# Will this change to a Trainium2 kernel pass its check?

The kernel runs 3 model parts in a row (qwen306, citri, f5) on the 8 cores of one Trainium2 chip. It is written with Tile and Bass and kept as a source tree under src/, which a build step joins into one file. The check builds it, runs it in the instruction-level simulator with the race detector on, and compares the outputs with a reference. The source before the change passes.

## The change

~~~diff
--- a/src/citri/gate.py
+++ b/src/citri/gate.py
@@ -11,7 +11,7 @@
     with Section(k, f"citri_gate{b}") as s:
         total = m = s.dve(nc.vector.tensor_reduce(out=t["pool"][:], in_=t["parts"][:].rearrange("p r f -> p f r"), axis=AX.X, op=ALU.add))
         s.sp.need(m)
-        k.stream.pump(s, fill)
+        k.stream.pump(s, fill, gentle=True)
         s.dve.need(m)
         m = s.dve(nc.vector.scalar_tensor_tensor(out=t["pool16"][:], in0=t["pool"][:], scalar=1.0 / POSITIONS, in1=c.span(f"b_down{b}"), op0=ALU.mult, op1=ALU.add))
         half = s.dve(nc.vector.tensor_scalar(out=t["lsh"][:, b, :], in0=c.span(f"ls{b}"), scalar1=0.5, scalar2=None, op0=ALU.mult))
--- a/src/citri/mix.py
+++ b/src/citri/mix.py
@@ -28,7 +28,7 @@
             warm(k, s, WARM["halo"], 4)
             s.pe.need(own)
             s.sp.need(own)
-            k.stream.pump(s, fill)
+            k.stream.pump(s, fill, gentle=True)
         u = []
         for i in range(CT):
             acc = part3(ar.bank(i // 3))[:, i % 3, :]
--- a/src/common/attend.py
+++ b/src/common/attend.py
@@ -49,16 +49,10 @@
         s.act.need(self.mixed[t])
         self.out[t] = self.collect(t, acc)
     def behind(self, t, h):
-        if h == 0:
-            if 0 <= t - 1 < len(self.keys):
-                self.normalize(t - 1)
-            if 0 <= t - 2 < len(self.keys):
-                self.bring(t - 2)
-        else:
-            if 0 <= t - 1 < len(self.keys):
-                self.turn(t - 1)
-            if 0 <= t - 2 < len(self.keys):
-                self.values(t - 2)
+        if t > 0:
+            self.turn(t - 1) if h else self.normalize(t - 1)
+        if t > 1:
+            self.values(t - 2) if h else self.bring(t - 2)
     def run(self):
         n = len(self.keys)
         for u in range(2 * n):
@@ -68,9 +62,12 @@
             self.softmax(u)
             self.behind(u // 2, u % 2)
             yield u
-        for t in (n, n + 1):
-            for h in range(2):
-                self.behind(t, h)
+        self.normalize(n - 1)
+        self.bring(n - 2)
+        self.values(n - 2)
+        self.turn(n - 1)
+        self.bring(n - 1)
+        self.values(n - 1)
         ar, last = self.k.arena, n - 1
         self.s.ends_at(self.turned[last], self.prob, self.k.consts.ident)
         self.s.ends_at(self.mixed[last], self.probT, self.v)
--- a/src/common/stream.py
+++ b/src/common/stream.py
@@ -1,6 +1,8 @@
 from src.common.arena import BF16, P, RING
 from src.common.order import Section
 SEMS = 12
+PIECE = 1024
+FLIGHT = 2
 class Item:
     def __init__(self, name, cols, parts):
         self.name, self.cols, self.parts = name, cols, parts
@@ -22,10 +24,11 @@
     def overwritten(self, item):
         end = item.at + 2 * item.cols
         return [o for o in self.order[: self.order.index(item)] if o.at < end and item.at < o.at + 2 * o.cols]
-    def fill(self, last, *after):
+    def fill(self, last, gentle=False):
         with Section(self.kit, f"stream_{last}") as s:
-            self.pump(s, last)
-    def pump(self, s, last, engines=()):
+            self.pump(s, last, gentle=gentle)
+    def pump(self, s, last, engines=(), gentle=False):
+        flight = []
         while self.issued < len(self.order):
             item = self.order[self.issued]
             self.issued += 1
@@ -34,7 +37,13 @@
                 if before.freed[0] is s:
                     s.sp.need(before.freed[1])
             for j, (view, src) in enumerate(item.parts):
-                item.mark = s.dma(item.sem, view(item.t), src, engines[j] if engines else None)
+                dst = view(item.t)
+                step = max(1, PIECE // dst.shape[-1]) if gentle and len(dst.shape) == 3 else dst.shape[1]
+                for c in range(0, dst.shape[1], step):
+                    s.sp.need(flight[-FLIGHT] if len(flight) >= FLIGHT else None)
+                    item.mark = s.dma(item.sem, dst[:, c : min(c + step, dst.shape[1])], src[:, c : min(c + step, dst.shape[1])], engines[j] if engines else None)
+                    if gentle:
+                        flight.append(item.mark)
             item.section = s
             s.ends_at(item.mark, item.t)
             if item.name == last:
--- a/src/f5/attention.py
+++ b/src/f5/attention.py
@@ -17,7 +17,7 @@
         nc.scalar.preload_act_table(ACT.Exp)
         s.ends_at(marks[0], f["hS"])
         s.ends_at(marks[-1], f["xb"], k.t["y1T"], f["mb"], f["nrm"], f["mod"], f["mod1"])
-def qkv(k, s, fill):
+def qkv(k, s):
     nc, f, c, ar = k.nc, k.f, k.consts, k.arena
     item, loaded = k.stream.use(s, "fqkv")
     warm(k, s, WARM["gather"], 7)
@@ -28,9 +28,6 @@
         for kk in range(KT):
             m = nc.tensor.matmul(ar.bank(j), w[:, kk, 128 * j : 128 * j + 128], f["hA"][:, :, kk, :], start=kk == 0, stop=kk == KT - 1)
         last = s.pe(m)
-        if j == 0:
-            s.sp.need(last)
-            k.stream.pump(s, fill)
         s.act.need(last)
         biased.append(s.act(nc.scalar.activation(f["qb"][:, j, :], ar.bank(j), ACT.Identity, bias=bias, scale=scale)))
     out = []
@@ -54,10 +51,10 @@
     s.ends_at(v, f["qb"])
     s.ends_at(out[1], f["t1"], f["t2"], f["turn"], f["cosT"], f["sinT"], f["bk8"], c.cols[2])
     return out[1], v
-def attention(k, fill):
+def attention(k):
     nc, f = k.nc, k.f
     with Section(k, "f5_attention") as s:
-        ready = qkv(k, s, fill)
+        ready = qkv(k, s)
         def scores(u, acc):
             i, h = u // 2, 64 * (u % 2)
             s.pe.need(*ready)
--- a/src/qwen306/attention.py
+++ b/src/qwen306/attention.py
@@ -1,7 +1,8 @@
 from src.common.attend import Attention
 from src.common.order import Section
-from src.qwen306.config import A_TILES, B_TILES, TILES
+from src.qwen306.config import A_TILES, B_TILES
 from src.qwen306.qkv import STEPS, Qkv
+ORDER = (0, 1, 2, 3, 7, 6, 5, 4)
 EARLY = 4
 def place_of(q, i):
     if i in A_TILES:
@@ -14,26 +15,26 @@
     with Section(k, "qwen_attention") as s:
         x = Qkv(k, s)
         def scores(u, acc):
-            i, h = u // 2, u % 2
+            i, h = ORDER[u // 2], u % 2
             n = 128 * (i + 1)
             for c0 in range(0, n, 512):
                 c1 = min(c0 + 512, n)
                 nc.tensor.matmul(acc[:, c0:c1], q["qkT"][:, h, 128 * i : 128 * i + 128], q["qkT"][:, 2, c0:c1], start=True, stop=c1 < n)
             return nc.tensor.matmul(acc[:, n - 128 : n], c.ident[:], c.mask[:], start=False, stop=True)
         def collect(t, acc):
-            dst, ns = place_of(q, t)
+            dst, ns = place_of(q, ORDER[t])
             return s.act(nc.scalar.copy(dst, acc.rearrange("p (h s t) -> p s h t", h=2, s=ns)))
         def room(u):
-            keys = x.ev_r[u // 2]
+            keys = x.ev_r[ORDER[u // 2]]
             if u < 2 * EARLY:
                 return ar.bank(7 * (u % 2)), (keys, a.exp.get(u - 2), x.ev_t[7])
             return ar.psum[u % 2], (keys, a.exp.get(u - 2), a.exp.get(u - 3), x.ev_r[7], x.ev_q[7])
-        a = Attention(k, s, [i + 1 for i in range(TILES)], q, 64, scores, collect, room, lambda u: u < 2 * EARLY or 7 in x.ev_r)
+        a = Attention(k, s, [i + 1 for i in ORDER], q, 64, scores, collect, room, lambda u: u < 2 * EARLY or 7 in x.ev_r)
         units = a.run()
         for t in range(STEPS):
-            x.step(t)
             if t >= STEPS - EARLY:
                 next(units), next(units)
+            x.step(t)
         for _ in units:
             pass
         x.close()
--- a/src/qwen306/qkv.py
+++ b/src/qwen306/qkv.py
@@ -3,7 +3,7 @@
 from src.qwen306.plan import QKV
 ALU, ACT = mybir.AluOpType, mybir.ActivationFunctionType
 STEPS = TILES + 5
-TURN_X, TURN_HEADS, PROJECT = 0, 1, 2
+TURN_X, TURN_HEADS, PROJECT = (0, 7), 1, (2, 3)
 class Qkv:
     def __init__(self, k, s):
         self.k, self.s, st = k, s, k.q["stat"]
@@ -12,10 +12,10 @@
         self.item, _ = k.stream.use(s, "wqkv")
         self.pe_t, self.ev_t, self.pe_q, self.ev_q, self.roped, self.pe_r, self.ev_r, self.rstd, self.sums, self.ee = ({} for _ in range(10))
     def step(self, t):
+        if t < TILES:
+            self.turn_x(t)
         if t == 1:
             self.scale_weights()
-        if t < TILES:
-            self.turn_x(t)
         if t == 3:
             self.rope_tables()
         if 3 <= t < TILES + 3:
@@ -26,8 +26,8 @@
             self.turn_heads(t - 5)
     def turn_x(self, i):
         nc, q, s = self.k.nc, self.k.q, self.s
-        bank = self.k.arena.bank16(TURN_X)
-        s.pe.need(self.ev_t.get(i - 1))
+        bank = self.k.arena.bank16(TURN_X[i % 2])
+        s.pe.need(self.ev_t.get(i - 2))
         for kk in range(KT):
             m = nc.tensor.transpose(bank[:, 128 * kk : 128 * kk + 128], q[f"xin{i}"][:, kk::8], self.k.consts.ident[:])
         self.pe_t[i] = s.pe(m)
@@ -62,7 +62,7 @@
         s.ends_at(self.tables, q["gain"], q["cos"], q["sin"])
     def project(self, i):
         nc, q, s = self.k.nc, self.k.q, self.s
-        acc = self.k.arena.bank(PROJECT + i % 2)
+        acc = self.k.arena.bank(PROJECT[i % 2])
         s.pe.need(self.scaled, self.ev_t[i], self.ev_q.get(i - 2))
         for name, at, n in QKV:
             s.pe.need(self.scaled_v if name == "v" else None)
--- a/src/schedule.py
+++ b/src/schedule.py
@@ -42,13 +42,13 @@
         halo.edges(k)
         halo.gather(k, x)
 def citri(k):
-    mix(k, 0, "cdown12")
-    citri_gate.gate(k, 0, "fup1")
+    mix(k, 0, "fwo0")
+    citri_gate.gate(k, 0, "fup3")
     qmlp.collect(k)
     qmlp.store(k)
     mix(k, 1, None)
     modulation(k)
-    citri_gate.gate(k, 1, "fup3")
+    citri_gate.gate(k, 1, "fdown3")
 def f5(k):
     f = k.f
     with exchange(k, f["hA"][:]) as x:
@@ -56,7 +56,7 @@
         x.all_gather(f["hA"][:].rearrange("p r k t -> p r (k t)"), f["hS"][:].rearrange("p k t -> p (k t)"), "R p f -> S p R f")
     citri_gate.turn_out(k)
     with exchange(k, f["mA"][:]) as x:
-        f5_attention.attention(k, "fdown3")
+        f5_attention.attention(k)
         x.all_to_all([(f["mA"][:], f["mS"][:])], "R p S t -> S p R t")
     citri_gate.store(k)
     with exchange(k, f["y2all"][:], stream="out") as x:
~~~

## Review

The diff splits gentle stream transfers into pieces with a flight list in src/common/stream.py and moves fills in src/schedule.py. In src/common/stream.py, how is an item placed, which semaphore does it take, and what orders a new transfer after the item it overwrites?

~~~text
$ cat -n src/common/stream.py | sed -n '1,70p'
1	from src.common.arena import BF16, P, RING
2	from src.common.order import Section
3	SEMS = 12
4	class Item:
5	    def __init__(self, name, cols, parts):
6	        self.name, self.cols, self.parts = name, cols, parts
7	        self.at = self.t = self.sem = self.mark = self.section = self.freed = None
8	class Stream:
9	    def __init__(self, kit):
10	        self.kit = kit
11	        self.sems = [kit.tc.alloc_semaphore(f"ring{i}") for i in range(SEMS)]
12	        self.items, self.order, self.issued, self.head = {}, [], 0, 0
13	    def plan(self, loads):
14	        for name, cols, parts in loads:
15	            self.items[name] = item = Item(name, cols, parts)
16	            if self.head + 2 * cols > RING:
17	                self.head = 0
18	            item.at, item.sem = self.head, self.sems[len(self.order) % SEMS]
19	            item.t = self.kit.arena.at(f"w_{name}", [P, cols], BF16, item.at)
20	            self.head += (2 * cols + 31) // 32 * 32
21	            self.order.append(item)
22	    def overwritten(self, item):
23	        end = item.at + 2 * item.cols
24	        return [o for o in self.order[: self.order.index(item)] if o.at < end and item.at < o.at + 2 * o.cols]
25	    def fill(self, last, *after):
26	        with Section(self.kit, f"stream_{last}") as s:
27	            self.pump(s, last)
28	    def pump(self, s, last, engines=()):
29	        while self.issued < len(self.order):
30	            item = self.order[self.issued]
31	            self.issued += 1
32	            for before in self.overwritten(item):
33	                assert before.freed, f"{item.name} would overwrite {before.name}, still in use"
34	                if before.freed[0] is s:
35	                    s.sp.need(before.freed[1])
36	            for j, (view, src) in enumerate(item.parts):
37	                item.mark = s.dma(item.sem, view(item.t), src, engines[j] if engines else None)
38	            item.section = s
39	            s.ends_at(item.mark, item.t)
40	            if item.name == last:
41	                return item
42	    def use(self, s, name):
43	        item = self.items[name]
44	        assert item.section is not None, f"{name} is not loaded yet"
45	        return item, (item.mark if item.section is s else None)
46	    def free(self, s, name, mark):
47	        self.items[name].freed = (s, mark)
48	        s.ends_at(mark, self.items[name].t)
~~~

The old plan places items in a ring and assigns a ring semaphore by index modulo SEMS = 12; the old pump waits with s.sp.need only when the earlier item was freed in the same Section. Marks come from s.dma of the Section imported from src/common/order.py. How does that file count, wait on and order dma marks, and what does need(None) do?

~~~text
$ cat -n src/common/order.py | sed -n '1,80p'
1	from typing import NamedTuple
2	class Mark(NamedTuple):
3	    lane: object
4	    n: int
5	class Lane:
6	    def __init__(self, engine, sem):
7	        self.engine, self.sem, self.n, self.seen = engine, sem, 0, {}
8	    def __call__(self, inst):
9	        inst.then_inc(self.sem, 1)
10	        self.n += 1
11	        return Mark(self, self.n)
12	    def need(self, *marks):
13	        for m in marks:
14	            if m is not None and self.seen.get(m.lane, 0) < m.n:
15	                self.engine.wait_ge(m.lane.sem, m.n)
16	                self.seen[m.lane] = m.n
17	class Section:
18	    def __init__(self, kit, name):
19	        self.kit, self.name, nc = kit, name, kit.nc
20	        self.pe = Lane(nc.tensor, kit.sems["pe"])
21	        self.act = Lane(nc.scalar, kit.sems["act"])
22	        self.dve = Lane(nc.vector, kit.sems["dve"])
23	        self.pool = Lane(nc.gpsimd, kit.sems["pool"])
24	        self.sp = Lane(nc.sync, kit.sems["sp"])
25	        self.dmas, self.ends, self.done = {}, {}, {}
26	    def __enter__(self):
27	        self.guard = self.kit.tc.tile_critical(name=self.name, done=self.done)
28	        self.guard.__enter__()
29	        return self
30	    def dma(self, sem, out, in_, engine=None):
31	        lane = self.dmas.setdefault(id(sem), Lane(None, sem))
32	        (engine or self.kit.nc.sync).dma_start(out=out, in_=in_).then_inc(sem, 16)
33	        lane.n += 16
34	        return Mark(lane, lane.n)
35	    def ends_at(self, mark, *tensors):
36	        for t in tensors:
37	            self.ends[id(t)] = (t, mark)
38	    def __exit__(self, *exc):
39	        if exc[0] is None:
40	            for t, mark in self.ends.values():
41	                self.done.setdefault((mark.lane.sem, mark.n), []).append(t[:])
42	            for lane in (self.pe, self.act, self.dve, self.pool, self.sp, *self.dmas.values()):
43	                if lane.n:
44	                    self.done.setdefault((lane.sem, lane.n), [])
45	        return self.guard.__exit__(*exc)
~~~

Answer: each dma adds 16 to its item's semaphore, Section lanes count from zero, and need skips None. Hazards: a wait on the second-last piece while the last piece increments the same ring semaphore; sync blocked by those waits; moved fills overwriting items not yet freed; PSUM banks in the reworked attention. Which pages or sources state the rule for a wait that several increments can meet?

~~~text
$ grep -rnE '(semaphore race|[Ss]emaphore.*(race|ambig|order|in flight|partial)|(race|ambig).*[Ss]emaphore)' docs
(library or docs, not printed)
~~~

The grep pointed to docs/trainium-docs/engines/05-dma-engines.md lines 131 and 147: hardware rings spread one transfer over up to 16 engines, and those that take part finish independently and each add one to the semaphore. With FLIGHT = 2, a gentle pump would wait on a piece while its successor has been issued. Does the section around these lines let that wait count when transfers share a ring, or name it a fault?

~~~text
$ cat -n docs/trainium-docs/engines/05-dma-engines.md | sed -n '126,182p'
(library or docs, not printed)
~~~

Answer: line 152 of docs/trainium-docs/engines/05-dma-engines.md says that with two transfers in flight on one semaphore, a wait for the first count can pass through the second transfer's early increments. The gentle pump appears to make that shape whenever an item has three pieces. Where does the simulator's race detector decide whether a wait may be met by different increments?

~~~text
$ grep -rnE '([Ss]emaphore ?[Rr]ace|SemaphoreRace|AmbiguousWait|sem_race|race_detect\w*)' lib/concourse
(library or docs, not printed)
~~~

The grep pointed to lib/concourse/race_detector.pyi line 42, a SemaphoreRace class derived from RaceCondition. The page said the two-in-flight wait may pass early; it did not show what the detector rejects. Does that stub say when SemaphoreRace is raised, and whether transfers issued by one engine in order on one semaphore are exempt?

~~~text
$ cat -n lib/concourse/race_detector.pyi | sed -n '1,75p'
(library or docs, not printed)
~~~

Answer: the stub declares SemaphoreRace and gives no condition for it, so the page's line 152 remains the rule that was read. The next condition is how many pieces an item makes: pieces follow dst.shape and PIECE. Where in src/ are the loads passed to plan listed, with their views and column counts, and where are pump, fill and free called?

~~~text
$ grep -rnE '(stream\.(plan|pump|fill|free|use)\(|"(cdown|fqkv|fwo|fup|fdown)|f"(cdown|cup|fwo|fup|fdown)|def (part3|LOADS|loads|weights))' src
src/citri/mix.py:31:            k.stream.pump(s, fill)
src/citri/mix.py:72:            item, loaded = k.stream.use(s, f"cup{b}{g}")
src/citri/mix.py:93:        downs = [k.stream.use(s, f"cdown{b}{j}") for j in range(3)]
src/citri/mix.py:111:            k.stream.free(s, f"cup{b}{j}", gelu[j])
src/citri/mix.py:112:            k.stream.free(s, f"cdown{b}{j}", last)
src/citri/gate.py:14:        k.stream.pump(s, fill)
src/citri/gate.py:18:        w, _ = k.stream.use(s, f"cse{b}")
src/citri/gate.py:45:        k.stream.free(s, f"cse{b}", last)
src/citri/plan.py:33:def loads(ins):
src/citri/plan.py:41:            out.append((f"cup{b}{j}", 3072, [(cut(6), rows(ins[f"citri_w_up{b}"][:, 512 * j : 512 * (j + 1)]))]))
src/citri/plan.py:43:            out.append((f"cdown{b}{j}", 3072, [(cut(4), rows(ins[f"citri_w_down{b}"][512 * j : 512 * (j + 1), :]))]))
src/schedule.py:19:        k.stream.plan(loads(k.ins))
src/schedule.py:29:    k.stream.fill("cup01")
src/schedule.py:34:        k.stream.fill("cup02")
src/schedule.py:38:    k.stream.fill("cse0")
src/schedule.py:45:    mix(k, 0, "cdown12")
src/schedule.py:46:    citri_gate.gate(k, 0, "fup1")
src/schedule.py:51:    citri_gate.gate(k, 1, "fup3")
src/schedule.py:59:        f5_attention.attention(k, "fdown3")
src/qwen306/start.py:14:        k.stream.pump(s, "wqkv", (nc.sync, nc.scalar, nc.scalar))
src/qwen306/start.py:35:    k.stream.fill("wo3")
src/qwen306/mlp.py:17:            item, loaded = k.stream.use(s, f"{w}{j}")
src/qwen306/mlp.py:27:                k.stream.free(s, f"{w}{j}", done[-1])
src/qwen306/mlp.py:39:    item = [k.stream.use(s, f"down{j}") for j in range(GROUPS)]
src/qwen306/mlp.py:89:            k.stream.free(s, f"down{j}", last)
src/qwen306/plan.py:44:def loads(ins):
src/qwen306/qkv.py:12:        self.item, _ = k.stream.use(s, "wqkv")
src/qwen306/qkv.py:112:        self.k.stream.free(s, "wqkv", self.pe_q[7])
src/qwen306/oproj.py:22:    need = [k.stream.use(s, f"wo{j}") for j in range(4)]
src/qwen306/oproj.py:48:        k.stream.free(s, f"wo{j}", heads)
src/f5/mlp.py:12:        wo = [k.stream.use(s, f"fwo{j}") for j in range(2)]
src/f5/mlp.py:29:            k.stream.free(s, f"fwo{j}", last)
src/f5/mlp.py:39:                item, loaded = k.stream.use(s, f"fup{2 * g + i // 4}")
src/f5/mlp.py:51:        downs = [k.stream.use(s, f"fdown{j}") for j in range(4)]
src/f5/mlp.py:68:            k.stream.free(s, f"fup{j}", up)
src/f5/mlp.py:69:            k.stream.free(s, f"fdown{j}", last)
src/f5/setup.py:50:            item, loaded = k.stream.use(s, f"fmod{i // 3}")
src/f5/setup.py:59:            k.stream.free(s, f"fmod{j}", last)
src/f5/plan.py:45:def loads(ins):
src/f5/plan.py:51:    out.append(("fqkv", 3072, [(cut(8, 128 * j, 128 * (j + 1)), rows(ins[f"f5_w_{n}"])) for j, n in enumerate("qkv")]))
(46 lines in all)
~~~

Answer: loads are built in src/citri/plan.py, src/f5/plan.py and src/qwen306/plan.py and planned at src/schedule.py:19; a cup item has 3072 columns and one part. Hazards of pieces and of ring overlap both need sizes. What shape do cut and rows give, and how large is RING?

~~~text
$ grep -rnE '(out\.append|out \+=|out = \[|return (out|\[)|def (cut|rows|loads|view)|RING|rearrange\("\(|lambda t|loads\(|from src.*loads)' src
src/citri/gate.py:67:                nc.sync.dma_start(out=rows.rearrange("(r t) d -> t r d", t=n), in_=all8[slot : slot + n])
src/citri/plan.py:33:def loads(ins):
src/citri/plan.py:34:    def cut(k):
src/citri/plan.py:35:        return lambda t: t[:, 0:3072].rearrange("p (k n) -> p k n", k=k)
src/citri/plan.py:36:    def rows(w):
src/citri/plan.py:37:        return w.rearrange("(k p) n -> p k n", p=P)
src/citri/plan.py:38:    out = []
src/citri/plan.py:41:            out.append((f"cup{b}{j}", 3072, [(cut(6), rows(ins[f"citri_w_up{b}"][:, 512 * j : 512 * (j + 1)]))]))
src/citri/plan.py:43:            out.append((f"cdown{b}{j}", 3072, [(cut(4), rows(ins[f"citri_w_down{b}"][512 * j : 512 * (j + 1), :]))]))
src/citri/plan.py:44:        out.append((f"cse{b}", 1344, [
src/citri/plan.py:45:            (lambda t: t[:, 0:576].rearrange("p (k n) -> p k n", k=6), rows(ins[f"citri_w_sq{b}"])),
src/citri/plan.py:46:            (lambda t: t[0:96, 576:1344], ins[f"citri_w_ex{b}"][:, :]),
src/citri/plan.py:48:    return out
src/schedule.py:19:        k.stream.plan(loads(k.ins))
src/qwen306/start.py:12:        ga = s.dma(k.loads[9], q["ga16"][:], ins["qwen306_g_a"].rearrange("(p k) -> p k", k=8), nc.scalar)
src/qwen306/start.py:17:        load = lambda sem, out, src: s.dma(k.loads[sem], out, src.rearrange("(i p) f -> p i f", p=128))
src/qwen306/mlp.py:71:            out = []
src/qwen306/mlp.py:74:                out.append(s.act(nc.scalar.copy(flat(q["partS"][:, 4 * b : 4 * b + 4, :]), ar.bank(4 + b))))
src/qwen306/mlp.py:112:            nc.sync.dma_start(out=out[384 + 64 * r0 : 384 + 64 * r1, :].rearrange("(r t) d -> t r d", t=64), in_=all8[0:64])
src/qwen306/mlp.py:115:                nc.sync.dma_start(out=rows.rearrange("(r t) d -> t r d", t=16), in_=all8[64 + 16 * j : 80 + 16 * j])
src/qwen306/plan.py:44:def loads(ins):
src/qwen306/plan.py:45:    def cut(k):
src/qwen306/plan.py:46:        return lambda t: t[:].rearrange("p (k n) -> p k n", k=k)
src/qwen306/plan.py:47:    def rows(w):
src/qwen306/plan.py:48:        return w.rearrange("(k p) n -> p k n", p=P)
src/qwen306/plan.py:49:    block = lambda at, n: lambda t: t[:, 8 * at : 8 * (at + n)].rearrange("p (k n) -> p k n", k=8)
src/qwen306/plan.py:50:    out = [("wqkv", 4096, [(block(at, n), ins[f"qwen306_w_{w}"].rearrange("(p k) n -> p k n", k=8)) for w, at, n in QKV])]
src/qwen306/plan.py:52:        out.append((f"wo{j}", 4096, [(cut(4), rows(ins["qwen306_w_o"][512 * j : 512 * (j + 1), :]))]))
src/qwen306/plan.py:55:            out.append((f"{w}{j}", 4096, [(cut(8), rows(ins[f"qwen306_w_{w}"][:, 512 * j : 512 * (j + 1)]))]))
src/qwen306/plan.py:57:        out.append((f"down{j}", 4096, [(cut(4), rows(ins["qwen306_w_down"][512 * j : 512 * (j + 1), :]))]))
src/qwen306/plan.py:58:    return out
src/common/arena.py:4:RING = 126 * 1024
src/common/arena.py:5:KEEP = RING
src/common/stream.py:1:from src.common.arena import BF16, P, RING
src/common/stream.py:16:            if self.head + 2 * cols > RING:
src/common/stream.py:24:        return [o for o in self.order[: self.order.index(item)] if o.at < end and item.at < o.at + 2 * o.cols]
src/common/consts.py:49:            mark = s.dma(sem, self.rows[page][r : r + n, 0:width], flat.rearrange("(r f) -> r f", f=width), engine)
src/build.py:40:    return out
src/build.py:152:        return [x.decode() for x in lines]
src/build.py:194:        out.append(f"# ---- {name}")
(57 lines in all)
~~~

Answer: cut gives cup items six rows of 512 and cdown items four rows; RING is 126 * 1024 bytes. PIECE over 512 makes two rows a piece, three pieces per cup item. The longer fills still may reach an item not yet freed. In src/schedule.py, in which order are loads planned and in which order do mix and gate run?

~~~text
$ cat -n src/schedule.py | sed -n '10,75p'
10	from src.f5.setup import modulation
11	from src.qwen306 import mlp as qmlp
12	from src.qwen306 import plan as qplan
13	from src.qwen306.attention import attention
14	from src.qwen306.oproj import own_x
15	from src.qwen306.start import start, turn_vectors, vectors
16	def plans(k):
17	    k.q, k.t, k.f = k.arena.plan(qplan.TABLE, "q"), k.arena.plan(cplan.TABLE, "c"), k.arena.plan(fplan.TABLE, "f") | k.arena.plan(fplan.KEPT, "f", KEEP)
18	    for loads in (qplan.loads, cplan.loads, fplan.loads):
19	        k.stream.plan(loads(k.ins))
20	def run(k):
21	    plans(k)
22	    qwen(k)
23	    citri(k)
24	    f5(k)
25	def qwen(k):
26	    q = k.q
27	    start(k)
28	    own_x(k)
29	    k.stream.fill("cup01")
30	    vectors(k)
31	    halves = [tuple(q[n][:, h].rearrange("p r h t -> p r (h t)") for n in ("mixA", "mixS")) for h in range(2)]
32	    with exchange(k, q["mixA"][:]) as x:
33	        attention(k)
34	        k.stream.fill("cup02")
35	        x.all_to_all(halves, "R p S f -> S p R f")
36	    turn_vectors(k)
37	    qmlp.own_pass(k)
38	    k.stream.fill("cse0")
39	    qmlp.partner_pass(k)
40	    with exchange(k, k.t["eA"][:]) as x:
41	        qmlp.finish(k)
42	        halo.edges(k)
43	        halo.gather(k, x)
44	def citri(k):
45	    mix(k, 0, "cdown12")
46	    citri_gate.gate(k, 0, "fup1")
47	    qmlp.collect(k)
48	    qmlp.store(k)
49	    mix(k, 1, None)
50	    modulation(k)
51	    citri_gate.gate(k, 1, "fup3")
52	def f5(k):
53	    f = k.f
54	    with exchange(k, f["hA"][:]) as x:
55	        f5_attention.enter(k)
56	        x.all_gather(f["hA"][:].rearrange("p r k t -> p r (k t)"), f["hS"][:].rearrange("p k t -> p (k t)"), "R p f -> S p R f")
57	    citri_gate.turn_out(k)
58	    with exchange(k, f["mA"][:]) as x:
59	        f5_attention.attention(k, "fdown3")
60	        x.all_to_all([(f["mA"][:], f["mS"][:])], "R p S t -> S p R t")
61	    citri_gate.store(k)
62	    with exchange(k, f["y2all"][:], stream="out") as x:
63	        f5_mlp.mlp(k)
64	        x.to_zero(f["y2all"][:], f["y2n"][:])
65	    f5_mlp.store(k)
~~~

Of the f5 items, the greps printed only the size of fqkv. The ring overlap of the moved fills fwo0, fup3 and fdown3 depends on these sizes. In src/f5/plan.py, what column counts, part shapes and order do fmod, fqkv, fwo, fup and fdown have?

~~~text
$ cat -n src/f5/plan.py | sed -n '36,68p'
36	    "mA": (50304, [P, 8, 64], BF16),
37	    "x2": (51328, [P, 8, 64], F32),
38	    "h2": (66816, [P, 8, 64], BF16),
39	    "hid": (67840, [P, 16, 64], BF16),
40	    "y2T": (69888, [P, 8, 64], BF16),
41	    "x16": (71168, [P, 8, 64], BF16),
42	    "y2n": (19456, [P, 512], BF16),
43	    "y2all": (24416, [P, 8, 512], BF16),
44	}
45	def loads(ins):
46	    def cut(k, a=0, b=None):
47	        return lambda t: t[:].rearrange("p (k n) -> p k n", k=k)[:, :, a:b]
48	    def rows(w):
49	        return w.rearrange("(k p) n -> p k n", p=P)
50	    out = [(f"fmod{j}", 3072, [(cut(8), rows(ins["f5_w_mod"][:, 384 * j : 384 * (j + 1)]))]) for j in range(2)]
51	    out.append(("fqkv", 3072, [(cut(8, 128 * j, 128 * (j + 1)), rows(ins[f"f5_w_{n}"])) for j, n in enumerate("qkv")]))
52	    out += [(f"fwo{j}", 4096, [(cut(4), rows(ins["f5_w_o"][512 * j : 512 * (j + 1), :]))]) for j in range(2)]
53	    out += [(f"fup{j}", 4096, [(cut(8), rows(ins["f5_w_up"][:, 512 * j : 512 * (j + 1)]))]) for j in range(4)]
54	    out += [(f"fdown{j}", 4096, [(cut(4), rows(ins["f5_w_down"][512 * j : 512 * (j + 1), :]))]) for j in range(4)]
55	    return out
~~~

Answer: cup12, cdown10 and fmod items follow cse0 in the plan; mix 0 runs before gate 0, gate 0 before mix 1 and gate 1. fdown items have four rows of 1024. The PSUM hazard is open: TURN_X now alternates banks 0 and 7, while ev_t[7] is the only ev_t mark that room waits on. In src/qwen306/qkv.py, which engine evicts tile 6 and tile 7?

~~~text
$ cat -n src/qwen306/qkv.py | sed -n '14,80p'
14	    def step(self, t):
15	        if t == 1:
16	            self.scale_weights()
17	        if t < TILES:
18	            self.turn_x(t)
19	        if t == 3:
20	            self.rope_tables()
21	        if 3 <= t < TILES + 3:
22	            self.project(t - 3)
23	        if 4 <= t < TILES + 4:
24	            self.norm(t - 4)
25	        if t >= 5:
26	            self.turn_heads(t - 5)
27	    def turn_x(self, i):
28	        nc, q, s = self.k.nc, self.k.q, self.s
29	        bank = self.k.arena.bank16(TURN_X)
30	        s.pe.need(self.ev_t.get(i - 1))
31	        for kk in range(KT):
32	            m = nc.tensor.transpose(bank[:, 128 * kk : 128 * kk + 128], q[f"xin{i}"][:, kk::8], self.k.consts.ident[:])
33	        self.pe_t[i] = s.pe(m)
34	        s.dve.need(self.pe_t[i], self.pe_q.get(i - 4))
35	        self.ev_t[i] = s.dve(nc.vector.tensor_copy(q["xT"][:, i % 4].rearrange("p k n -> p (k n)"), bank))
36	        s.act.need(self.rstd.get(i - 1))
37	        a = s.act(nc.scalar.activation(q["junkx"][:], q[f"xin{i}"][:], ACT.Square, accum_out=self.ssx[:, i : i + 1]))
38	        col = lambda ap: ap[:, i : i + 1]
39	        s.pool.need(a)
40	        a = s.pool(nc.gpsimd.tensor_scalar(out=col(self.ex), in0=col(self.ssx), scalar1=1.0 / D, scalar2=EPS, op0=ALU.mult, op1=ALU.add))
41	        s.pool.need(a)
42	        self.ee[i] = s.pool(nc.gpsimd.tensor_scalar(out=col(self.eex), in0=col(self.ex), scalar1=EPS, scalar2=None, op0=ALU.mult))
43	        self.rstd[i] = s.pool(nc.gpsimd.tensor_tensor(out=col(self.rx), in0=col(self.ex), in1=self.k.consts.minus_half[:], op=ALU.pow))
44	    def scale_weights(self):
45	        nc, q, s = self.k.nc, self.k.q, self.s
46	        for name, at, n in QKV:
47	            for kk in range(KT):
48	                w, g = self.item.t[:, 8 * at + n * kk : 8 * at + n * kk + n], q["ga"][:, kk : kk + 1]
49	                if name == "v":
50	                    self.scaled_v = s.act(nc.scalar.activation(w, w, ACT.Copy, scale=g))
51	                else:
52	                    self.scaled = s.dve(nc.vector.tensor_scalar(out=w, in0=w, scalar1=g, scalar2=None, op0=ALU.mult))
53	        s.ends_at(self.scaled, q["ga"])
54	    def rope_tables(self):
55	        nc, q, s = self.k.nc, self.k.q, self.s
56	        for kind in range(2):
57	            wide = lambda e: q["gain"][:, 128 * kind + e : 128 * kind + e + 64].unsqueeze(1).to_broadcast([128, 8, 64])
58	            for e in (0, 64):
59	                nc.vector.tensor_tensor(out=q["ropeA"][:, :, kind, e : e + 64], in0=q["cos"][:], in1=wide(e), op=ALU.mult)
60	            nc.vector.scalar_tensor_tensor(out=q["ropeB"][:, :, kind, 0:64], in0=q["sin"][:], scalar=-1.0, in1=wide(64), op0=ALU.mult, op1=ALU.mult)
61	            self.tables = s.dve(nc.vector.tensor_tensor(out=q["ropeB"][:, :, kind, 64:128], in0=q["sin"][:], in1=wide(0), op=ALU.mult))
62	        s.ends_at(self.tables, q["gain"], q["cos"], q["sin"])
63	    def project(self, i):
64	        nc, q, s = self.k.nc, self.k.q, self.s
65	        acc = self.k.arena.bank(PROJECT + i % 2)
66	        s.pe.need(self.scaled, self.ev_t[i], self.ev_q.get(i - 2))
67	        for name, at, n in QKV:
68	            s.pe.need(self.scaled_v if name == "v" else None)
69	            for kk in range(KT):
70	                m = nc.tensor.matmul(acc[:, at : at + n], q["xT"][:, i % 4, kk, :], self.item.t[:, 8 * at + n * kk : 8 * at + n * kk + n], start=kk == 0, stop=kk == KT - 1)
71	        self.pe_q[i] = s.pe(m)
72	        s.act.need(self.pe_q[i], self.roped.get(i - 2), self.ev_q.get(i - 2))
73	        s.act(nc.scalar.copy(q["qk"][:, i % 2, :], acc[:, 0:384]))
74	        for h in range(3):
75	            self.sums[i] = s.act(nc.scalar.activation(q["junk"][:, i % 2, 128 * h : 128 * h + 128], acc[:, 128 * h : 128 * h + 128], ACT.Square, accum_out=self.ssh[:, i, h : h + 1]))
76	        s.act.need(self.rstd[i])
77	        self.ev_q[i] = s.act(nc.scalar.activation(q["V"][:, i, :], acc[:, 384:512], ACT.Identity, scale=self.rx[:, i : i + 1]))
78	    def norm(self, i):
79	        nc, q, s = self.k.nc, self.k.q, self.s
80	        s.dve.need(self.sums[i], self.ee[i])
~~~

Answer: line 35 evicts every turned tile on DVE, so ev_t[7] covers the earlier evictions and bank 0 stays ordered. Left open is the attention order: EARLY units before step and the flattened tail. In src/common/attend.py, which waits guard turn, bring and values, and what happens when ahead(8) is false at unit 7?

~~~text
$ cat -n src/common/attend.py | sed -n '6,80p'
6	        self.emit, self.collect, self.room, self.ahead = scores, collect, room or self.pairs, ahead
7	        self.rows = RowStats(self.stat[:, stats:], 2 * len(keys))
8	        self.score, self.exp, self.norm, self.turned, self.back, self.mixed, self.out, self.acc = ({} for _ in range(8))
9	    def p(self, u):
10	        return self.prob[:, u // 2 % 2, u % 2, 0 : 128 * self.keys[u // 2]]
11	    def pairs(self, u):
12	        return self.k.arena.psum[u % 2], (self.exp.get(u - 2),)
13	    def scores(self, u):
14	        self.acc[u], ready = self.room(u)
15	        self.s.pe.need(*ready)
16	        self.score[u] = self.s.pe(self.emit(u, self.acc[u]))
17	    def softmax(self, u):
18	        acc = self.acc[u][:, 0 : 128 * self.keys[u // 2]]
19	        self.exp[u] = exp_rows(self.k, self.s, self.rows, u, acc, self.p(u), self.score[u], self.turned.get(u // 2 - 2))
20	    def normalize(self, t):
21	        self.norm[t] = normalize(self.k, self.s, self.rows, 2 * t, [self.p(2 * t), self.p(2 * t + 1)], [self.exp[2 * t], self.exp[2 * t + 1]])
22	    def turn(self, t):
23	        s, chunks = self.s, []
24	        s.pe.need(self.norm[t])
25	        for b in range(0, self.keys[t], 4):
26	            bank = self.k.arena.bank16(4 + b // 4)
27	            s.pe.need(*(self.back[o][b // 4] for o in (t - 1, t - 2) if o in self.back and len(self.back[o]) > b // 4))
28	            for kt in range(b, min(b + 4, self.keys[t])):
29	                for h in range(2):
30	                    at = 256 * (kt - b) + 128 * h
31	                    m = self.k.nc.tensor.transpose(bank[:, at : at + 128], self.prob[:, t % 2, h, 128 * kt : 128 * kt + 128], self.k.consts.ident[:])
32	            chunks.append(s.pe(m))
33	        self.turned[t], self.chunks = chunks[-1], chunks
34	    def bring(self, t):
35	        nc, s, self.back[t] = self.k.nc, self.s, []
36	        for b in range(0, self.keys[t], 4):
37	            on_dve = b == 0 and (t % 2 == 1 or self.keys[t] > 6)
38	            mover = s.dve if on_dve else s.act
39	            mover.need(self.chunks[b // 4], self.mixed.get(t - 2))
40	            end = min(b + 4, self.keys[t])
41	            dst, src = self.probT[:, t % 2, 256 * b : 256 * end], self.k.arena.bank16(4 + b // 4)[:, 0 : 256 * (end - b)]
42	            self.back[t].append(mover(nc.vector.tensor_copy(dst, src) if on_dve else nc.scalar.copy(dst, src)))
43	    def values(self, t):
44	        s, acc = self.s, self.k.arena.bank(6)[:, 0:256]
45	        s.pe.need(*self.back[t], self.out.get(t - 1))
46	        for kt in range(self.keys[t]):
47	            m = self.k.nc.tensor.matmul(acc, self.v[:, kt, :], self.probT[:, t % 2, 256 * kt : 256 * kt + 256], start=kt == 0, stop=kt == self.keys[t] - 1)
48	        self.mixed[t] = s.pe(m)
49	        s.act.need(self.mixed[t])
50	        self.out[t] = self.collect(t, acc)
51	    def behind(self, t, h):
52	        if h == 0:
53	            if 0 <= t - 1 < len(self.keys):
54	                self.normalize(t - 1)
55	            if 0 <= t - 2 < len(self.keys):
56	                self.bring(t - 2)
57	        else:
58	            if 0 <= t - 1 < len(self.keys):
59	                self.turn(t - 1)
60	            if 0 <= t - 2 < len(self.keys):
61	                self.values(t - 2)
62	    def run(self):
63	        n = len(self.keys)
64	        for u in range(2 * n):
65	            for v in (u, u + 1):
66	                if v < 2 * n and v not in self.score and (v == u or self.ahead(v)):
67	                    self.scores(v)
68	            self.softmax(u)
69	            self.behind(u // 2, u % 2)
70	            yield u
71	        for t in (n, n + 1):
72	            for h in range(2):
73	                self.behind(t, h)
74	        ar, last = self.k.arena, n - 1
75	        self.s.ends_at(self.turned[last], self.prob, self.k.consts.ident)
76	        self.s.ends_at(self.mixed[last], self.probT, self.v)
77	        self.s.ends_at(self.norm[last], self.stat)
78	        self.s.ends_at(self.exp[2 * n - 1], ar.psum[0], ar.psum[1])
79	        self.s.ends_at(self.mixed[last], ar.psum[2])
80	        self.s.ends_at(self.out[last], ar.psum[3])
~~~

Answer: src/common/attend.py lines 19, 24, 27, 39 and 45 guard softmax, turn, bring and values; a false ahead(8) makes line 66 leave that score to unit 8. The tail keeps bring(n-2) before turn(n-1), so self.chunks fits. The attention hazard closes on these lines. The wait between pieces stays open: does the check reject it?

## Verdict

1. The change cuts gentle fills into pieces, those of one item on one ring semaphore, moves fills, swaps attention order and turn banks.
2. Before, stream.py:36-39 issued an item's parts without waiting between them and kept the last mark. order.py:30-34 adds 16 per transfer to the item's semaphore.
3. Now mix 0 pumps cup10, after cse0 in the plan. citri/plan.py:35 and 41 give six rows of 512; PIECE 1024 // 512 = 2 rows, hence 6 / 2 = 3 pieces. Pieces one and two are issued, then sync waits for 16 before piece three. Both increment that semaphore, to 16 + 16 = 32. Nothing orders piece two's increments behind piece one's completion.
4. Line 152 of 05-dma-engines.md says such a wait can pass through the later transfer's increments. The wait only paces, so data is likely intact, but it can be met by different increments. The stub gave no condition for SemaphoreRace; rejection is likely, not read.
5. Turn banks: qkv.py:35 evicts every tile on DVE in order, so ev_t[7] covers banks 0 and 7.
6. Attention: attend.py:27, 39 and 45 keep their waits; the tail preserves chunk order.
7. Ring overlap: mix 0 runs before gate 0, and mix 1 before gate 1; mix.py:111-112 and gate.py:45 free cup, cdown and cse items. The qwen group count was not read, so exact overlaps remain open with less weight.

Forecast: semaphore race.

## The check

~~~text
tile_stack_qwen306_citri_f5.py: 30 modules, 1538 lines
E   concourse.bass_interp.WorkerRaceCondition: Worker process crashed during simulation: 1 (exit code 1), 2 (exit code 1), 3 (exit code 1), 4 (exit code 1), 5 (exit code 1), 6 (exit code 1), 7 (exit code 1), 8 (exit code 1)
E   Worker 1 raised bass_rust.SemaphoreRace: SP (I-3445) waits for semaphore $130 ring9 >= 32, which can be met by SP (I-3442) (incremented it to 32) and also by SP (I-3443) (incremented it to 48): on hardware the wait may pass after either.
E   (The other workers' errors are in this exception's `raised`, and on stderr.)
1 failed
~~~

## Finding the cause

The run answered yes: SP's wait on ring9 >= 32 can be met by the increment to 32 or to 48. A cure that keeps two pieces in flight may put them on two semaphores, so the end of one tile may depend on two marks. What does lib/concourse/tile.py say about done in tile_critical, and may one tile be listed under two entries?

~~~text
$ grep -rnE '(def tile_critical|done=|`done`|done:|\bdone\[)' lib/concourse/tile.py
(nothing)
~~~

That pattern matched nothing in lib/concourse/tile.py, so the done rule was not shown. In the docs, how does a critical section's done map treat a tensor listed under two semaphore counts?

~~~text
$ grep -rnE '(done=|`done`|done = \{)' docs/trainium-docs/programming-models
(library or docs, not printed)
~~~

Answer: docs/trainium-docs/programming-models/02-tile.md, line 147, says that a tile listed under more than one key counts as done once each of those values has been reached, with values counted from the section's entry. Around these lines, how is a semaphore that consecutive sections share counted?

~~~text
$ cat -n docs/trainium-docs/programming-models/02-tile.md | sed -n '133,164p'
(library or docs, not printed)
~~~

The message names I-3445 as the waiting instruction and I-3442 and I-3443 as the two increments on ring9. Which source lines of src/common/stream.py and which section does check.log give for that wait, and do other cores report the same one?

~~~text
$ grep -rnE '(SemaphoreRace|I-344[0-9]|stream\.py|stream_|citri_)' check.log
3:INFO: coresim shared blob: 0.05GiB/core x 8 cores = 0.40GiB (poisoned at alloc) less 0.23GiB of inputs used in place; top mems: qwen306_w_o=0.00GiB, f5_w_up=0.00GiB, f5_w_down=0.00GiB, qwen306_w_up=0.00GiB, qwen306_w_gate=0.00GiB, qwen306_w_down=0.00GiB, citri_w_up1=0.00GiB, citri_w_up0=0.00GiB; the run needs 0.2GiB 
29:bass_rust.SemaphoreRace: SP (I-3445) waits for semaphore $130 ring9 >= 32, which can be met by SP (I-3442) (incremented it to 32) and also by SP (I-3443) (incremented it to 48): on hardware the wait may pass after either.
43:bass_rust.SemaphoreRace: SP (I-3445) waits for semaphore $130 ring9 >= 32, which can be met by SP (I-3442) (incremented it to 32) and also by SP (I-3443) (incremented it to 48): on hardware the wait may pass after either.
57:bass_rust.SemaphoreRace: SP (I-3445) waits for semaphore $130 ring9 >= 32, which can be met by SP (I-3442) (incremented it to 32) and also by SP (I-3443) (incremented it to 48): on hardware the wait may pass after either.
71:bass_rust.SemaphoreRace: SP (I-3445) waits for semaphore $130 ring9 >= 32, which can be met by SP (I-3442) (incremented it to 32) and also by SP (I-3443) (incremented it to 48): on hardware the wait may pass after either.
85:bass_rust.SemaphoreRace: SP (I-3445) waits for semaphore $130 ring9 >= 32, which can be met by SP (I-3442) (incremented it to 32) and also by SP (I-3443) (incremented it to 48): on hardware the wait may pass after either.
99:bass_rust.SemaphoreRace: SP (I-3445) waits for semaphore $130 ring9 >= 32, which can be met by SP (I-3442) (incremented it to 32) and also by SP (I-3443) (incremented it to 48): on hardware the wait may pass after either.
113:bass_rust.SemaphoreRace: SP (I-3445) waits for semaphore $130 ring9 >= 32, which can be met by SP (I-3442) (incremented it to 32) and also by SP (I-3443) (incremented it to 48): on hardware the wait may pass after either.
127:bass_rust.SemaphoreRace: SP (I-3445) waits for semaphore $130 ring9 >= 32, which can be met by SP (I-3442) (incremented it to 32) and also by SP (I-3443) (incremented it to 48): on hardware the wait may pass after either.
142:E   Worker 1 raised bass_rust.SemaphoreRace: SP (I-3445) waits for semaphore $130 ring9 >= 32, which can be met by SP (I-3442) (incremented it to 32) and also by SP (I-3443) (incremented it to 48): on hardware the wait may pass after either.
147:INFO     concourse:_compat.py:1108 coresim shared blob: 0.05GiB/core x 8 cores = 0.40GiB (poisoned at alloc) less 0.23GiB of inputs used in place; top mems: qwen306_w_o=0.00GiB, f5_w_up=0.00GiB, f5_w_down=0.00GiB, qwen306_w_up=0.00GiB, qwen306_w_gate=0.00GiB, qwen306_w_down=0.00GiB, citri_w_up1=0.00GiB, citri_w_up0
~~~

A second set of ring semaphores needs room in the kernel's semaphore budget. Where in src/ are semaphores allocated, and does any other file read a Stream item's sem, mark or the sems list?

~~~text
$ grep -rnE '(alloc_semaphore|\.sems\b|item\.sem|item\.mark|SEMS|FLIGHT)' src
src/common/kit.py:10:        self.sems = {n: tc.alloc_semaphore(f"lane_{n}") for n in LANES}
src/common/kit.py:11:        self.loads = [tc.alloc_semaphore(f"load{i}") for i in range(15)]
src/common/stream.py:3:SEMS = 12
src/common/stream.py:5:FLIGHT = 2
src/common/stream.py:13:        self.sems = [kit.tc.alloc_semaphore(f"ring{i}") for i in range(SEMS)]
src/common/stream.py:20:            item.at, item.sem = self.head, self.sems[len(self.order) % SEMS]
src/common/stream.py:43:                    s.sp.need(flight[-FLIGHT] if len(flight) >= FLIGHT else None)
src/common/stream.py:44:                    item.mark = s.dma(item.sem, dst[:, c : min(c + step, dst.shape[1])], src[:, c : min(c + step, dst.shape[1])], engines[j] if engines else None)
src/common/stream.py:46:                        flight.append(item.mark)
src/common/stream.py:48:            s.ends_at(item.mark, item.t)
src/common/stream.py:54:        return item, (item.mark if item.section is s else None)
src/common/order.py:20:        self.pe = Lane(nc.tensor, kit.sems["pe"])
src/common/order.py:21:        self.act = Lane(nc.scalar, kit.sems["act"])
src/common/order.py:22:        self.dve = Lane(nc.vector, kit.sems["dve"])
src/common/order.py:23:        self.pool = Lane(nc.gpsimd, kit.sems["pool"])
src/common/order.py:24:        self.sp = Lane(nc.sync, kit.sems["sp"])
src/common/exchange.py:11:        self.k, self.cc, self.sem = k, cc, cc.sems[0]
~~~

Answer: nine of the eleven check.log matches repeat the ring9 wait, the other two are INFO lines on the shared blob, and none names a line of stream.py or a section; src/ allocates semaphores in kit.py and stream.py. By line 157 of 02-tile.md, in a section with done= Tile raises each wait_ge of the body on a listed semaphore by the count which that semaphore had when the section was entered, which fits 16 + 16 = 32. Do two alternating pace semaphores make each pacing wait unambiguous and let each tile end on both counts?

The message names SP waiting for ring9 >= 32, while one SP transfer raised ring9 to 32 and the next to 48. Tile adds the listed semaphore's count at the section's entry to the wait, so with 16 already on ring9 likely from an earlier item, the wait is 16 + 16 = 32 and the two increments are pieces one and two of one item. In src/common/stream.py, lines 43-44 issue both pieces on item.sem and then, before piece three, need flight[-FLIGHT], the mark of piece one, with piece two still in flight on the same semaphore. Its early increments can fill the count. The change set this off by splitting items into pieces with FLIGHT = 2; before, parts of an item were not waited for singly.

~~~diff
--- a/src/common/stream.py
+++ b/src/common/stream.py
@@ -11,6 +11,7 @@
     def __init__(self, kit):
         self.kit = kit
         self.sems = [kit.tc.alloc_semaphore(f"ring{i}") for i in range(SEMS)]
+        self.pace = [kit.tc.alloc_semaphore(f"pace{i}") for i in range(FLIGHT)]
         self.items, self.order, self.issued, self.head = {}, [], 0, 0
     def plan(self, loads):
         for name, cols, parts in loads:
@@ -41,11 +42,14 @@
                 step = max(1, PIECE // dst.shape[-1]) if gentle and len(dst.shape) == 3 else dst.shape[1]
                 for c in range(0, dst.shape[1], step):
                     s.sp.need(flight[-FLIGHT] if len(flight) >= FLIGHT else None)
-                    item.mark = s.dma(item.sem, dst[:, c : min(c + step, dst.shape[1])], src[:, c : min(c + step, dst.shape[1])], engines[j] if engines else None)
+                    sem = self.pace[len(flight) % FLIGHT] if gentle else item.sem
+                    item.mark = s.dma(sem, dst[:, c : min(c + step, dst.shape[1])], src[:, c : min(c + step, dst.shape[1])], engines[j] if engines else None)
                     if gentle:
                         flight.append(item.mark)
             item.section = s
             s.ends_at(item.mark, item.t)
+            for m in flight[-FLIGHT:-1]:
+                s.done.setdefault((m.lane.sem, m.n), []).append(item.t[:])
             if item.name == last:
                 return item
     def use(self, s, name):
~~~

The check likely passes. Each pace semaphore then has one piece in flight at a time, so the wait before the next piece on it has one possible increment. A tile is finished when both of its last pieces have landed. Outputs likely match the reference.

~~~text
tile_stack_qwen306_citri_f5.py: 30 modules, 1542 lines
Relative error of output 0 in the simulator: 2.984e-03
Relative error of output 1 in the simulator: 3.466e-03
Relative error of output 2 in the simulator: 4.301e-03
1 passed
~~~

The fix was run again with one part left out at a time (lines of the changed kernel):
- src/common/stream.py:14: needed; without it: E   AttributeError: 'common_stream__Stream' object has no attribute 'pace'
- src/common/stream.py:44: needed; without it: E   concourse.bass_interp.WorkerRaceCondition: Worker process crashed during simulation: 1 (exit code 1), 2 (exit code 1), 3 (exit code 1), 4 (exit code 1), 5 (exit code 1), 6 (exit code 1), 7 (exit c
- src/common/stream.py:49: not needed, the check passes without it.

What is left of the fix, which passes:

~~~diff
--- a/src/common/stream.py
+++ b/src/common/stream.py
@@ -11,6 +11,7 @@
     def __init__(self, kit):
         self.kit = kit
         self.sems = [kit.tc.alloc_semaphore(f"ring{i}") for i in range(SEMS)]
+        self.pace = [kit.tc.alloc_semaphore(f"pace{i}") for i in range(FLIGHT)]
         self.items, self.order, self.issued, self.head = {}, [], 0, 0
     def plan(self, loads):
         for name, cols, parts in loads:
@@ -41,7 +42,8 @@
                 step = max(1, PIECE // dst.shape[-1]) if gentle and len(dst.shape) == 3 else dst.shape[1]
                 for c in range(0, dst.shape[1], step):
                     s.sp.need(flight[-FLIGHT] if len(flight) >= FLIGHT else None)
-                    item.mark = s.dma(item.sem, dst[:, c : min(c + step, dst.shape[1])], src[:, c : min(c + step, dst.shape[1])], engines[j] if engines else None)
+                    sem = self.pace[len(flight) % FLIGHT] if gentle else item.sem
+                    item.mark = s.dma(sem, dst[:, c : min(c + step, dst.shape[1])], src[:, c : min(c + step, dst.shape[1])], engines[j] if engines else None)
                     if gentle:
                         flight.append(item.mark)
             item.section = s
~~~

## Why

As changed, the gentle pump in src/common/stream.py issues every piece of an item on item.sem. With FLIGHT = 2, SP waits for the second-last piece issued before issuing another; within one item the last one issued is then on the same semaphore. The check raised SemaphoreRace: SP's wait for ring9 >= 32 could be met by the increment to 32 and by the one to 48. The message does not name the item. With gentle pieces alternating on two pace semaphores and the need line unchanged, the check passed; with item.sem back, WorkerRaceCondition returned. The extra done entry was not needed.

In these runs, SP's wait for one piece failed with a later piece already issued on its semaphore; alternating semaphores held, as did the earlier pump, without waits between an item's parts.

Read before the verdict: src/common/stream.py:1-70, src/common/order.py:1-80, docs/trainium-docs/engines/05-dma-engines.md:126-182, lib/concourse/race_detector.pyi:1-75, src/schedule.py:10-75, src/f5/plan.py:36-68, src/qwen306/qkv.py:14-80, src/common/attend.py:6-80.
